# Will this change to a Trainium2 kernel pass its check?

The kernel runs 3 model parts in a row (pe, gru, lumina) on the 8 cores of one Trainium2 chip. It is written with Tile and Bass and kept as a source tree under src/, which a build step joins into one file. The check builds it, runs it in the instruction-level simulator with the race detector on, and compares the outputs with a reference. The source before the change passes.

## The change

~~~diff
--- a/src/common/banks.py
+++ b/src/common/banks.py
@@ -9,11 +9,13 @@
     ("max", (0, 1, 2, 3), "qkv", "att", ("tile", "q", "k")),
     ("score", (4, 5), "att", "att", ()),
     ("out", (6, 7), "att", "att", ()),
-    ("own", (2, 3), "wo", "wo", ()),
-    ("wo", (0, 1, 2, 3), "wo", "wo", ("own",)),
+    ("own", (2, 3), "att", "att", ("max",)),
+    ("wo", (0, 1, 2, 3), "wo", "wo", ()),
+    ("norm_b", (0, 1), "wo", "wo", ("wo",)),
+    ("wo_b", (6,), "wo", "wo", ()),
     ("norm", (4, 5), "wo", "wo", ()),
     ("mod", (7,), "wo", "up", ()),
-    ("warm_wo", (6,), "wo", "wo", ()),
+    ("warm_wo", (3,), "wo", "wo", ("wo",)),
     ("up", (0, 1, 2, 3, 6, 7, 4, 5), "up", "up", ("mod",)),
     ("down", (0, 1, 2, 3), "down", "down", ()),
     ("rows0", (4, 7), "gru_out", "gru_out", ()),
--- a/src/common/norm.py
+++ b/src/common/norm.py
@@ -16,7 +16,13 @@
     k.act.after(k.act, m)
     m = k.act.mark(nc.scalar.activation(out=rstd, in_=ln, func=ACT.Exp, scale=-0.5))
     return m
-def feature_norm(k, x, x_mark, parts, c, sq, ln, rstd, chunks, n, width, eps, banks, out, gain, bias, idle=None):
+def finish(steps):
+    while True:
+        try:
+            next(steps)
+        except StopIteration as end:
+            return end.value
+def feature_norm(k, x, x_mark, parts, c, sq, ln, rstd, chunks, n, width, eps, banks, out, gain, bias):
     nc, sb = k.nc, k.sb
     total = sums(k, parts, banks[0], n)
     mean = sb.bank(banks[0])[:, 0:n].unsqueeze(1).broadcast_to([P, chunks, n])
@@ -27,16 +33,13 @@
         centred[a] = k.dve.mark(
             nc.vector.scalar_tensor_tensor(out=c[:, a:b], in0=mean[:, a:b], scalar=-1.0 / width, in1=x[:, a:b], op0=ALU.mult, op1=ALU.add)
         )
-    if idle:
-        idle(0)
-    for a, b in ((0, half), (half, chunks)):
         k.act.after(k.dve, centred[a])
         m = k.act.mark(nc.scalar.activation(out=sq[:, a:b], in_=c[:, a:b], func=ACT.Square))
         squares += [(sq[:, i], k.act, m) for i in range(a, b)]
+    yield
     total = sums(k, squares, banks[1], n)
-    if idle:
-        idle(1)
     m = root(k, banks[1], n, total, width, eps, ln, rstd)
+    yield
     k.dve.after(k.act, m)
     k.dve.after(k.dve, centred[half])
     scaled = [k.dve.mark(nc.vector.tensor_mul(c[:, a:b], c[:, a:b], rstd.unsqueeze(1).broadcast_to([P, half, n]))) for a, b in ((0, half), (half, chunks))]
@@ -47,22 +50,23 @@
             last = affine(k, line, out[:, i], c[:, i], gain(i), bias(i))
         marks.append((line, last))
     return marks
-def short_norm(k, x_mark, x, xb, c, sq, ln, rstd, chunks, n, width, eps, banks, out, gain, bias, idle, follow):
+def short_norm(k, x_mark, x, xb, c, sq, ln, rstd, chunks, n, width, eps, banks, out, gain, bias, follow):
     nc, sb, half = k.nc, k.sb, chunks // 2
     wide = lambda column: column.unsqueeze(2).broadcast_to([P, column.shape[1], n])
     row = lambda ap, count=chunks: ap.unsqueeze(1).broadcast_to([P, count, n])
     total = sums(k, [(xb[:, i], k.dve, x_mark - 1) for i in range(chunks)], banks[0], n)
-    idle(0)
     k.dve.after(k.pe, total)
     k.dve.after(k.dve, x_mark)
     centred = k.dve.chain(nc.vector.scalar_tensor_tensor(out=c, in0=row(sb.bank(banks[0])[:, 0:n]), scalar=-1.0 / width, in1=x, op0=ALU.mult, op1=ALU.add))
     k.act.after(k.dve, centred)
     squared = k.act.mark(nc.scalar.activation(out=sq, in_=c, func=ACT.Square))
+    yield
     total = sums(k, [(sq[:, i], k.act, squared) for i in range(chunks)], banks[1], n)
-    idle(1)
     m = root(k, banks[1], n, total, width, eps, ln, rstd)
     k.dve.after(k.act, squared)
-    k.dve.chain(nc.vector.tensor_mul(c, c, wide(gain)))
+    gained = k.dve.mark(nc.vector.tensor_mul(c, c, wide(gain)))
+    yield
+    k.dve.after(k.dve, gained)
     k.dve.after(k.act, m)
     for i, part in enumerate((slice(0, half), slice(half, chunks))):
         k.dve.chain(nc.vector.tensor_mul(c[:, part], c[:, part], row(rstd, half)))
--- a/src/gru/layer.py
+++ b/src/gru/layer.py
@@ -6,7 +6,7 @@
     up = k.up_done
     for items, mark in ((load.input_weights(k), up[0]), (load.recurrent_weights(k), up[3]), (between, up[7]), (load.output_weights(k), up[7])):
         for key, out, in_ in items:
-            k.stream.push(key, out, in_, [(k.pe, mark)])
+            k.stream.push(key, out, in_, [(k.pe, mark), (k.dve, k.x2_moved)])
 def small_loads(k, free):
     batch = Batch(k.tc, "gru_small")
     for line, mark in free:
--- a/src/lumina/load.py
+++ b/src/lumina/load.py
@@ -9,9 +9,8 @@
     w, sb = k.ins["lumina_w_o"], k.sb
     return [("l_w_o0", sb.l_w_o[:, 0], w[0:128, :]), ("l_w_o1", sb.l_w_o[0:64, 1], w[128:192, :])]
 def mod_weights(k):
-    sb, src = k.sb, rows(k, "lumina_w_mod")
-    parts = ((sb.l_w_mod1, 768, 256), (sb.l_w_mod0, 0, 640), (sb.l_w_mod2, 640, 128), (sb.l_w_mod3, 1024, 128))
-    return [(f"l_mod{i}", dst[:, :, :], src[:, :, at : at + n]) for i, (dst, at, n) in enumerate(parts)]
+    src = rows(k, "lumina_w_mod")
+    return [(f"l_mod{i}", k.sb.l_w_mod[:, 4 * i : 4 * i + 4], src[:, 4 * i : 4 * i + 4]) for i in range(3)]
 def mlp_weights(k):
     sb, out = k.sb, []
     for key, dst, name in (("l_gate", sb.l_w_gate, "lumina_w_gate"), ("l_up", sb.l_w_up, "lumina_w_up")):
--- a/src/lumina/mod.py
+++ b/src/lumina/mod.py
@@ -16,13 +16,11 @@
     return k.pool.mark(nc.gpsimd.tensor_scalar_mul(sb.l_silu[:, :], sb.l_c0[:, :], 0.5))
 def chunk(k, j, silu):
     nc, sb = k.nc, k.sb
-    w, key, at = {5: (sb.l_w_mod2, "l_mod2", 0), 6: (sb.l_w_mod1, "l_mod0", 0), 7: (sb.l_w_mod1, "l_mod0", 1), 8: (sb.l_w_mod3, "l_mod3", 0)}.get(
-        j, (sb.l_w_mod0, "l_mod1", j)
-    )
     k.pe.after(k.pool, silu)
-    k.stream.wait(k.pe, key)
+    for i in range(3):
+        k.stream.wait(k.pe, f"l_mod{i}")
     for c in range(KC):
-        inst = nc.tensor.matmul(sb.bank(BANK)[:, j : j + 1], lhsT=w[:, c, at * P : (at + 1) * P], rhs=sb.l_silu[:, c : c + 1], start=(c == 0), stop=(c == KC - 1))
+        inst = nc.tensor.matmul(sb.bank(BANK)[:, j : j + 1], lhsT=sb.l_w_mod[:, c, j * P : (j + 1) * P], rhs=sb.l_silu[:, c : c + 1], start=(c == 0), stop=(c == KC - 1))
     return inst
 def columns(k, silu, blocks):
     for j in blocks:
--- a/src/lumina/output.py
+++ b/src/lumina/output.py
@@ -35,9 +35,13 @@
         chunks = slice(6 * half, 6 * half + 6)
         k.pool.after(k.dve, mark)
         k.x.gather(f"h2{'ab'[half]}", sb.l_h2all[:, :, chunks].rearrange("p r c t -> p r (c t)"), sb.l_h2[:, chunks].rearrange("p c t -> p (c t)"), (k.pool, "att1"))
-    norm.short_norm(
+    steps = norm.short_norm(
         k, x2_mark, sb.l_x2[:, :, :], sb.l_x2b[:, :, :], sb.l_c[:, :, :], sb.l_sq2[:, :, :], sb.l_rstd[:, 1], sb.l_rstd[:, 0], KC, OWN, WIDTH,
-        consts.eps(k, EPS), BANKS_NORM, sb.l_h2[:, :, :], sb.l_g2[:, :], mod.vector(k, SHIFT_M, 0, KC), lambda i: warm(k, BANK_SPARE, (4, 8)[i]), gather,
+        consts.eps(k, EPS), BANKS_NORM, sb.l_h2[:, :, :], sb.l_g2[:, :], mod.vector(k, SHIFT_M, 0, KC), gather,
     )
+    for count in (4, 8):
+        next(steps)
+        warm(k, BANK_SPARE, count)
+    norm.finish(steps)
     return x2_mark
 
--- a/src/lumina/plan.py
+++ b/src/lumina/plan.py
@@ -6,10 +6,7 @@
 ROWS = (
     ("l_w_qkv", W0, (P, 12, 576), BF, "down", "l_qkv"),
     ("l_w_o", W0 + 13824, (P, 2, 1536), BF, "down", "l_wo"),
-    ("l_w_mod0", A0 + 29184, (P, 12, 640), BF, "wo", "wo"),
-    ("l_w_mod3", A0 + 44544, (P, 12, 128), BF, "wo", "wo"),
-    ("l_w_mod1", 4096, (P, 12, 256), BF, "att", "wo"),
-    ("l_w_mod2", A0 + 20736, (P, 12, 128), BF, "wo", "wo"),
+    ("l_w_mod", W_DN + 32768, (P, 12, 1152), BF, "att", "wo"),
     ("l_w_gate", W0 + 47616, (P, 12, 512), BF, "gru", "l_ff"),
     ("l_w_up", W0 + 59904, (P, 12, 512), BF, "gru", "l_ff"),
     ("l_w_down", W0 + 72192, (P, 4, 1536), BF, "gru", "l_down"),
--- a/src/main.py
+++ b/src/main.py
@@ -17,7 +17,7 @@
         self.pool, self.sp = Line(tc, nc.gpsimd, "pool"), Line(tc, nc.sync, "sp")
         self.stream, self.x = Stream(tc, self.sp), Exchange(tc, nc)
         self.up_done, self.wo_done, self.down_done, self.cols, self.mod, self.norms, self.send_free = {}, 0, 0, 0, 0, None, 0
-        self.gains = 0
+        self.gains = self.x2_moved = 0
         self.sb = Arena(tc.nc, [*consts.ROWS, *vectors.ROWS, *pe_plan.ROWS, *gru_plan.ROWS, *lumina_plan.ROWS])
         consts.name_matrices(self.sb)
 def input_shard_spec():
--- a/src/pe/attention.py
+++ b/src/pe/attention.py
@@ -83,7 +83,7 @@
     k.pe.after(k.pool, p.blank)
     k.pe.after(k.act, n.copied[TILES - 1])
     return State(k)
-def run(k, p, s):
+def run(k, p, s, after_maxes):
     for i in (1, 2):
         p.turns[i, 1].hold(k.pe)
     for which in range(2):
@@ -104,6 +104,8 @@
             p.late[i]()
         while maxes and len(maxes) > beside - (i + 1) * beside / (len(units) - SPARE):
             maxes.pop(0)()
+            if not maxes:
+                after_maxes()
         if 2 <= i < len(units) + 2:
             job, t, tiles = units[i - 2]
             k.pe.after(k.dve, p.values[2])
--- a/src/pe/layer.py
+++ b/src/pe/layer.py
@@ -32,29 +32,23 @@
     k.pe.after(k.act, projected.tables)
     k.cols = vectors.turn(k, loads.late, project.BANK_SPARE)
     silu = mod.condition(k, (k.pool, k.cols))
-    attention.run(k, projected, s)
+    x_marks = []
+    attention.run(k, projected, s, lambda: x_marks.append(output.own_transposed(k, loads.own, s.max_ring.read[s.max_ring.count - 1])))
     k.sp.after(k.pe, projected.last)
     k.sp.after(k.pe, projected.turns[2, 0].turned)
     k.sp.after(k.dve, projected.turns[2, 0].raw)
     load.own_rows(k, loads.own)
-    for key, out, in_ in (*load.down_weights(k)[4:], *lumina_load.mod_weights(k)[:1]):
+    for key, out, in_ in lumina_load.mod_weights(k):
         k.stream.push(key, out, in_)
-    mod_loads = lumina_load.mod_weights(k)
-    k.x.departed(k.sp, k.x.sent)
-    for (key, out, in_), free in zip(mod_loads[1:3], ((k.pe, s.weighed[2, 1, 9]), (k.dve, s.divided[2, 1]))):
-        k.stream.push(key, out, in_, [free])
-    x_mark = output.own_transposed(k, loads.own, (s.max_ring.read[s.max_ring.count - 1],) * 2)
-    k.stream.push(*mod_loads[3], [(k.dve, x_mark)])
-    warm(k, attention.BANKS_SCORE[1], 7)
-    def idle(i):
-        if i == 0:
-            k.pe.after(k.dve, s.divided[2, 1])
-            mod.columns(k, silu, (6, 7))
-            warm(k, banks.of("warm_wo"), 4)
-        else:
-            k.mod = mod.columns(k, silu, (0, 1, 2, 3, 4, 5, 8))
-            warm(k, banks.of("warm_wo"), 4)
-    h2 = output.run(k, x_mark, s, idle)
+    for h in range(2):
+        k.pe.after(k.dve, s.divided[2, h])
+    def columns(*blocks):
+        def call():
+            k.mod = mod.columns(k, silu, blocks)
+        return call
+    h2 = output.run(k, x_marks[0], (columns(0, 1, 2), columns(3, 4, 5), columns(6, 7, 8)))
+    for key, out, in_ in load.down_weights(k)[4:]:
+        k.stream.push(key, out, in_, [(k.pe, k.mod)])
     tables.use(k, tables.GELU)
     act, x2_mark = mlp.up(k, h2, (mod.BANK, mod.send(k, k.mod, h2)))
     tables.use(k, tables.GATES)
--- a/src/pe/mlp.py
+++ b/src/pe/mlp.py
@@ -23,7 +23,8 @@
             k.up_done[j // 4] = k.pe.n
     bias = sb.v_bdls[:, :].unsqueeze(2).broadcast_to([P, KC, OWN])
     k.dve.after(*ready[-1])
-    return act, k.dve.mark(nc.vector.tensor_tensor(out=sb.pe_x2[:, :, :], in0=sb.pe_x2[:, :, :], in1=bias, op=ALU.add))
+    k.x2_moved = k.dve.mark(nc.vector.tensor_tensor(out=sb.pe_x2[:, :, :], in0=sb.pe_x2e[:, :, :], in1=bias, op=ALU.add))
+    return act, k.x2_moved
 def down(k, act, x2_mark, follow):
     nc, sb = k.nc, k.sb
     y = {}
--- a/src/pe/output.py
+++ b/src/pe/output.py
@@ -1,49 +1,78 @@
 from src.common import banks, consts, norm, vectors
 from src.common.names import ALU, P
 from src.pe.config import EPS, KC, OWN, WIDTH
-BANKS, BANKS_OWN, BANKS_NORM = banks.of("wo"), banks.of("own"), banks.of("norm")
+BANKS, BANK_B, BANKS_OWN, BANKS_NORM, BANKS_NORM_B = (banks.of(name) for name in ("wo", "wo_b", "own", "norm", "norm_b"))
+A, B = slice(0, P), slice(P, OWN)
 def own_transposed(k, batch, free):
     nc, sb = k.nc, k.sb
     batch.done(k.pe)
+    k.pe.after(*free)
     for half in range(2):
         ps = sb.bank_bf(BANKS_OWN[half])[:, 0 : 4 * OWN].rearrange("p (k t) -> p k t", k=4)
-        k.pe.after(*free[half])
         for i in range(4):
             c = 4 * half + i
             nc.tensor.transpose(ps[:, i, 0:P], sb.pe_xo[:, 0, c * P : (c + 1) * P], sb.k_ident[:, :])
             inst = nc.tensor.transpose(ps[:, i, P:OWN], sb.pe_xo[0:32, 1, c * P : (c + 1) * P], sb.k_ident[0:32, 0:32])
         k.dve.after(k.pe, k.pe.mark(inst))
-        mark = k.dve.mark(nc.vector.tensor_copy(sb.pe_xT[:, 4 * half : 4 * half + 4], ps))
+        rows, bias = slice(4 * half, 4 * half + 4), sb.v_bols[:, 4 * half : 4 * half + 4].unsqueeze(2).broadcast_to([P, 4, OWN])
+        k.dve.after(k.pool, k.cols)
+        mark = k.dve.mark(nc.vector.tensor_tensor(out=sb.pe_x2e[:, rows], in0=ps, in1=bias, op=ALU.add))
     return mark
-def run(k, x_mark, attention, idle):
+def first_tokens(k, x_mark):
     nc, sb = k.nc, k.sb
-    bias = sb.v_bols[:, :].unsqueeze(2).broadcast_to([P, KC, OWN])
-    k.dve.after(k.dve, x_mark)
-    k.dve.after(k.pool, k.cols)
-    for h in range(2):
-        k.dve.after(k.pe, attention.weighed[2, h, 9])
-    added = k.dve.mark(nc.vector.tensor_tensor(out=sb.pe_x2[:, :, :], in0=sb.pe_xT[:, :, :], in1=bias, op=ALU.add))
-    for j in range(3):
+    for j in range(2):
         k.x.arrived(k.pe, f"mix{j}")
     for i in range(2):
         k.stream.wait(k.pe, f"w_o{i}")
     k.pe.after(k.dve, x_mark)
+    k.dve.after(k.dve, x_mark)
     read, parts = {}, []
     for m in range(KC):
-        ps = sb.bank(BANKS[m % 4])[:, 0:OWN]
+        ps = sb.bank(BANKS[m % 4])[:, 0:P]
         k.pe.after(k.dve, read.get(m - 4))
         for r in range(KC):
-            inst = nc.tensor.matmul(ps, lhsT=sb.w_o[:, r, m * P : (m + 1) * P], rhs=sb.pe_mixall[:, r], start=(r == 0), stop=(r == KC - 1))
+            inst = nc.tensor.matmul(ps, lhsT=sb.w_o[:, r, m * P : (m + 1) * P], rhs=sb.pe_mixall[:, r, A], start=(r == 0), stop=(r == KC - 1))
         k.dve.after(k.pe, k.pe.mark(inst))
-        k.dve.after(k.dve, added)
-        read[m] = k.dve.mark(
-            nc.vector.scalar_tensor_tensor(out=sb.pe_x2[:, m], in0=ps, scalar=vectors.col(k, "pe_ls_a", m), in1=sb.pe_x2[:, m], op0=ALU.mult, op1=ALU.add)
-        )
+        x = sb.pe_x2e[:, m, A]
+        read[m] = k.dve.mark(nc.vector.scalar_tensor_tensor(out=x, in0=ps, scalar=vectors.col(k, "pe_ls_a", m), in1=x, op0=ALU.mult, op1=ALU.add))
         k.act.after(k.dve, read[m])
-        parts.append((sb.pe_x2b[:, m], k.act, k.act.mark(nc.scalar.copy(sb.pe_x2b[:, m], sb.pe_x2[:, m]))))
-    k.wo_done = k.pe.n
-    return norm.feature_norm(
-        k, sb.pe_x2[:, :, :], read[KC - 1], parts, sb.pe_c[:, :, :], sb.pe_sq[:, :, :], sb.pe_rstd[:, 1], sb.pe_rstd[:, 0], KC, OWN, WIDTH,
-        consts.eps(k, EPS), BANKS_NORM, sb.pe_h2[:, :, :], lambda i: vectors.col(k, "pe_g_m", i), lambda i: vectors.col(k, "pe_b_m", i), idle,
+        parts.append((sb.pe_x2b[:, m, A], k.act, k.act.mark(nc.scalar.copy(sb.pe_x2b[:, m, A], x))))
+    return read[KC - 1], parts
+def last_tokens(k):
+    nc, sb = k.nc, k.sb
+    k.x.arrived(k.pe, "mix2")
+    n = OWN - P
+    ps = sb.bank(BANK_B)[:, 0 : KC * n].rearrange("p (m t) -> p m t", t=n)
+    for m in range(KC):
+        for r in range(KC):
+            w = sb.w_o[:, r, m * P : (m + 1) * P]
+            inst = nc.tensor.matmul(ps[:, m], lhsT=w, rhs=sb.pe_mixall[:, r, B], start=m + r == 0, stop=r == KC - 1, skip_group_check=True)
+    k.wo_done = k.pe.mark(inst)
+    k.dve.after(k.pe, k.wo_done)
+    x, t, scale = sb.pe_x2e[:, :, B], sb.pe_cb[:, :, :], vectors.col(k, "pe_ls_a", 0, KC).unsqueeze(2).broadcast_to([P, KC, n])
+    k.dve.chain(nc.vector.tensor_mul(t, ps, scale))
+    k.dve.mark(nc.vector.tensor_add(sb.pe_x2b[:, :, B], t, x))
+    return k.dve.mark(nc.vector.tensor_add(x, t, x))
+def run(k, x_mark, beside):
+    sb, eps = k.sb, consts.eps(k, EPS)
+    mark, parts = first_tokens(k, x_mark)
+    first = norm.feature_norm(
+        k, sb.pe_x2e[:, :, A], mark, parts, sb.pe_c[:, :, :], sb.pe_sq[:, :, A], sb.pe_rstd[:, 1, A], sb.pe_rstd[:, 0, A], KC, P, WIDTH,
+        eps, BANKS_NORM, sb.pe_h2[:, :, A], lambda i: vectors.col(k, "pe_g_m", i), lambda i: vectors.col(k, "pe_b_m", i),
     )
+    next(first)
+    beside[0]()
+    mark, ready = last_tokens(k), []
+    next(first)
+    last = norm.short_norm(
+        k, mark, sb.pe_x2e[:, :, B], sb.pe_x2b[:, :, B], sb.pe_cb[:, :, :], sb.pe_sq[:, :, B], sb.pe_rstd[:, 1, B], sb.pe_rstd[:, 0, B], KC, OWN - P,
+        WIDTH, eps, BANKS_NORM_B, sb.pe_h2[:, :, B], vectors.col(k, "pe_g_m", 0, KC), vectors.col(k, "pe_b_m", 0, KC), lambda i, m: ready.append((k.dve, m)),
+    )
+    next(last)
+    beside[1]()
+    next(last)
+    marks = norm.finish(first)
+    beside[2]()
+    norm.finish(last)
+    return [marks[0], marks[1], ready[-1]]
 
--- a/src/pe/plan.py
+++ b/src/pe/plan.py
@@ -7,7 +7,7 @@
     ("w_o", W_O, (P, 8, 1024), BF, "start", "wo"),
     ("w_up", W_UP, (P, 8, 8, 512), BF, "start", "up"),
     ("w_dn", W_DN, (P, DN_HEAD, 1024), BF, "start", "down"),
-    ("w_dn_tail", W_DN + DN_HEAD * 2048, (P, 32 - DN_HEAD, 1024), BF, "att", "down"),
+    ("w_dn_tail", W_DN + DN_HEAD * 2048, (P, 32 - DN_HEAD, 1024), BF, "up", "down"),
     ("pe_x", X_TILES, (P, 10, 1024), BF, "start", "qkv"),
     ("pe_hT", A0, (P, 8, 1280), BF, "start", "qkv"),
     ("pe_hn", W_DN + 32768, (P, 4, 1024), BF, "start", "qkv"),
@@ -32,10 +32,11 @@
     ("pe_rl", A0 + 22720, (P, 512), F32, "att", "att"),
     ("pe_mix", A0 + 24768, (P, 8, 160), BF, "att", "wo"),
     ("pe_xo", A0 + 44544, (P, 2, 1024), BF, "att", "att"),
-    ("pe_xT", A0 + 52224, (P, 8, 160), BF, "att", "wo"),
-    ("pe_x2", A0, (P, 8, 160), F32, "wo", "down"),
+    ("pe_x2e", W_QKV, (P, 8, 160), F32, "att", "up"),
+    ("pe_x2", A0, (P, 8, 160), F32, "up", "down"),
     ("pe_x2b", A0 + 5120, (P, 8, 160), BF, "wo", "wo"),
-    ("pe_c", A0 + 7680, (P, 8, 160), F32, "wo", "wo"),
+    ("pe_c", A0 + 7680, (P, 8, 128), F32, "wo", "wo"),
+    ("pe_cb", A0 + 11776, (P, 8, 32), F32, "wo", "wo"),
     ("pe_sq", A0 + 12800, (P, 8, 160), BF, "wo", "wo"),
     ("pe_h2", A0 + 15360, (P, 8, 160), BF, "wo", "up"),
     ("pe_rstd", A0 + 17920, (P, 2, 160), F32, "wo", "wo"),
~~~

## Review

Nothing has been read yet; the change moves mod weights to one tile, splits the wo projection by tokens and re-plans banks. Which files make up src/, and which of them hold the memory plan, the lines and the stream?

~~~text
$ wc -l src/*
     1 src/NAME
   206 src/build.py
    34 src/common/arena.py
    62 src/common/banks.py
    35 src/common/consts.py
    26 src/common/exchange.py
    29 src/common/lines.py
     7 src/common/names.py
    69 src/common/norm.py
    22 src/common/results.py
    50 src/common/rope.py
    13 src/common/sections.py
    52 src/common/softmax.py
     1 src/common/stages.py
    30 src/common/stream.py
     6 src/common/tables.py
    57 src/common/vectors.py
     4 src/common/warm.py
     5 src/gru/config.py
    48 src/gru/layer.py
    18 src/gru/load.py
    43 src/gru/output.py
    25 src/gru/plan.py
    49 src/gru/state.py
    85 src/gru/steps.py
    47 src/lumina/attention.py
    11 src/lumina/config.py
    51 src/lumina/enter.py
    51 src/lumina/fold.py
    20 src/lumina/layer.py
    25 src/lumina/load.py
    59 src/lumina/mlp.py
    44 src/lumina/mod.py
    42 src/lumina/output.py
    77 src/lumina/plan.py
    70 src/lumina/project.py
    29 src/lumina/reduce.py
    36 src/main.py
   116 src/pe/attention.py
    11 src/pe/config.py
   142 src/pe/first.py
    68 src/pe/layer.py
    33 src/pe/load.py
    64 src/pe/mlp.py
    42 src/pe/norm.py
    48 src/pe/output.py
    45 src/pe/plan.py
    84 src/pe/project.py
    66 src/schedule.py
  2258 total
~~~

The listing named src/pe/plan.py with 45 lines, and the diff gives w_dn_tail and pe_x2 other stages and adds pe_x2e and pe_cb there. Which offsets and stages do the other rows of that plan hold?

~~~text
$ cat -n src/pe/plan.py | sed -n '1,45p'
1	from src.common.names import BF, F32, P
2	W_QKV, W_O, W_UP, W_DN, A0 = 4096, 10240, 26624, 92160, 157696
3	X_TILES = W_DN + 45056
4	DN_HEAD = 16
5	ROWS = (
6	    ("w_qkv", W_QKV, (P, 3, 8, P), BF, "start", "qkv"),
7	    ("w_o", W_O, (P, 8, 1024), BF, "start", "wo"),
8	    ("w_up", W_UP, (P, 8, 8, 512), BF, "start", "up"),
9	    ("w_dn", W_DN, (P, DN_HEAD, 1024), BF, "start", "down"),
10	    ("w_dn_tail", W_DN + DN_HEAD * 2048, (P, 32 - DN_HEAD, 1024), BF, "att", "down"),
11	    ("pe_x", X_TILES, (P, 10, 1024), BF, "start", "qkv"),
12	    ("pe_hT", A0, (P, 8, 1280), BF, "start", "qkv"),
13	    ("pe_hn", W_DN + 32768, (P, 4, 1024), BF, "start", "qkv"),
14	    ("pe_qb", A0 + 20736, (P, 2, 2, 512), BF, "start", "qkv"),
15	    ("pe_t1", A0 + 26624, (P, 2, 512), BF, "start", "qkv"),
16	    ("pe_t2", W_DN + 40960, (P, 2, 512), BF, "start", "qkv"),
17	    ("pe_cvb", A0 + 28672, (P, P), F32, "start", "qkv"),
18	    ("pe_qa", A0 + 29184, (P, 2, 1280), BF, "start", "att"),
19	    ("pe_ka", A0 + 34304, (P, 2, 1280), BF, "start", "att"),
20	    ("pe_va", A0 + 39424, (P, 10, 256), BF, "start", "att"),
21	    ("pe_cosT", A0 + 44544, (P, 1280), BF, "start", "qkv"),
22	    ("pe_sinT", A0 + 47104, (P, 1280), BF, "start", "qkv"),
23	    ("pe_mixall", A0 + 49664, (P, 8, 160), BF, "start", "wo"),
24	    ("v_bqkv", A0 + 53504, (1, 3, P), BF, "start", "qkv"),
25	    ("pe_angn", A0 + 52224, (P, 2, 10, 32), BF, "start", "qkv"),
26	    ("pe_angx", W_DN + 43008, (P, 8, 2, 32, 2), BF, "start", "qkv"),
27	    ("pe_PT0", A0, (P, 10, 512), BF, "att", "att"),
28	    ("pe_PT1", A0 + 10240, (P, 10, 512), BF, "att", "att"),
29	    ("pe_m2", A0 + 20480, (P, 2, 4, 2), F32, "att", "att"),
30	    ("pe_m1", A0 + 20608, (P, 2, 4), BF, "att", "att"),
31	    ("pe_ln", A0 + 20672, (P, 512), F32, "att", "att"),
32	    ("pe_rl", A0 + 22720, (P, 512), F32, "att", "att"),
33	    ("pe_mix", A0 + 24768, (P, 8, 160), BF, "att", "wo"),
34	    ("pe_xo", A0 + 44544, (P, 2, 1024), BF, "att", "att"),
35	    ("pe_xT", A0 + 52224, (P, 8, 160), BF, "att", "wo"),
36	    ("pe_x2", A0, (P, 8, 160), F32, "wo", "down"),
37	    ("pe_x2b", A0 + 5120, (P, 8, 160), BF, "wo", "wo"),
38	    ("pe_c", A0 + 7680, (P, 8, 160), F32, "wo", "wo"),
39	    ("pe_sq", A0 + 12800, (P, 8, 160), BF, "wo", "wo"),
40	    ("pe_h2", A0 + 15360, (P, 8, 160), BF, "wo", "up"),
41	    ("pe_rstd", A0 + 17920, (P, 2, 160), F32, "wo", "wo"),
42	    ("pe_hid", A0 + 29184, (P, 32, 160), BF, "up", "down"),
43	    ("pe_y0", A0 + 19200, (P, 8, 160), BF, "down", "l_att"),
44	    ("pe_y0n", A0 + 21760, (P, 2, 1024), BF, "down", "l_qkv"),
45	)
~~~

plan.py puts pe_hn, pe_t2, pe_angx and the first part of pe_x, all ending at qkv, inside the range l_w_mod now takes. Which waits stand before the l_w_mod and pe_xo loads in src/pe/layer.py?

~~~text
$ cat -n src/pe/layer.py | sed -n '1,68p'
1	from src.common import banks, consts, tables, vectors
2	from src.common.lines import Batch
3	from src.common.warm import warm
4	from src.gru import layer as gru_layer
5	from src.lumina import layer as lumina_layer
6	from src.lumina import load as lumina_load
7	from src.lumina import mod
8	from src.pe import attention, first, load, mlp, output, project
9	from src.pe.config import TILES
10	class Loads:
11	    def __init__(self, k):
12	        tc = k.tc
13	        self.early, self.late, self.consts, self.qkv = (Batch(tc, n) for n in ("early", "late", "consts", "qkv"))
14	        self.angles, self.own = Batch(tc, "angles"), Batch(tc, "own")
15	        self.x = [Batch(tc, f"x{t}") for t in range(TILES)]
16	def start(k):
17	    loads = Loads(k)
18	    load.x_and_weights(k, loads.x, loads.qkv)
19	    consts.load(k, loads.consts)
20	    tables.use(k, tables.GATES)
21	    vectors.load_early(k, loads.early)
22	    load.angles(k, loads.angles)
23	    vectors.load_late(k, loads.late)
24	    return loads
25	def run(k):
26	    nc, sb = k.nc, k.sb
27	    loads = start(k)
28	    loads.x[TILES - 1].done(k.sp)
29	    for key, out, in_ in (*load.output_weights(k), *load.up_weights(k), *load.down_weights(k)[:4]):
30	        k.stream.push(key, out, in_)
31	    projected, s = first.run(k, loads)
32	    k.pe.after(k.act, projected.tables)
33	    k.cols = vectors.turn(k, loads.late, project.BANK_SPARE)
34	    silu = mod.condition(k, (k.pool, k.cols))
35	    attention.run(k, projected, s)
36	    k.sp.after(k.pe, projected.last)
37	    k.sp.after(k.pe, projected.turns[2, 0].turned)
38	    k.sp.after(k.dve, projected.turns[2, 0].raw)
39	    load.own_rows(k, loads.own)
40	    for key, out, in_ in (*load.down_weights(k)[4:], *lumina_load.mod_weights(k)[:1]):
41	        k.stream.push(key, out, in_)
42	    mod_loads = lumina_load.mod_weights(k)
43	    k.x.departed(k.sp, k.x.sent)
44	    for (key, out, in_), free in zip(mod_loads[1:3], ((k.pe, s.weighed[2, 1, 9]), (k.dve, s.divided[2, 1]))):
45	        k.stream.push(key, out, in_, [free])
46	    x_mark = output.own_transposed(k, loads.own, (s.max_ring.read[s.max_ring.count - 1],) * 2)
47	    k.stream.push(*mod_loads[3], [(k.dve, x_mark)])
48	    warm(k, attention.BANKS_SCORE[1], 7)
49	    def idle(i):
50	        if i == 0:
51	            k.pe.after(k.dve, s.divided[2, 1])
52	            mod.columns(k, silu, (6, 7))
53	            warm(k, banks.of("warm_wo"), 4)
54	        else:
55	            k.mod = mod.columns(k, silu, (0, 1, 2, 3, 4, 5, 8))
56	            warm(k, banks.of("warm_wo"), 4)
57	    h2 = output.run(k, x_mark, s, idle)
58	    tables.use(k, tables.GELU)
59	    act, x2_mark = mlp.up(k, h2, (mod.BANK, mod.send(k, k.mod, h2)))
60	    tables.use(k, tables.GATES)
61	    for line in (k.act, k.dve):
62	        k.x.departed(line, k.x.sent)
63	    gru_layer.prefetch(k, lumina_load.projection_weights(k))
64	    lumina_layer.prefetch_early(k)
65	    k.gains = mod.gains(k)
66	    entry = gru_layer.Entry(k, gru_layer.small_loads(k, [(k.pe, k.wo_done)]))
67	    angles = lumina_layer.Angles(k)
68	    return mlp.down(k, act, x2_mark, entry.chunk), entry, angles
~~~

The waits of lines 36 to 38 come right before own_rows at line 39; the change puts own_transposed inside attention.run (line 35), ahead of line 39. Does Batch.done in src/common/lines.py take the count reached when it is called, or the whole count?

~~~text
$ cat -n src/common/lines.py | sed -n '1,29p'
1	class Line:
2	    def __init__(self, tc, engine, name):
3	        self.e, self.name = engine, name
4	        self.sem = tc.alloc_semaphore(f"line_{name}")
5	        self.n = 0
6	        self.seen = {}
7	    def mark(self, inst):
8	        inst.then_inc(self.sem, 1)
9	        self.n += 1
10	        return self.n
11	    def chain(self, inst):
12	        value = self.mark(inst)
13	        self.after(self, value)
14	        return value
15	    def after(self, line, value):
16	        if value and self.seen.get(line.name, 0) < value:
17	            self.e.wait_ge(line.sem, value)
18	            self.seen[line.name] = value
19	class Batch:
20	    def __init__(self, tc, name):
21	        self.name, self.sem, self.n = name, tc.alloc_semaphore(f"batch_{name}"), 0
22	    def load(self, engine, out, in_):
23	        engine.dma_start(out=out, in_=in_).then_inc(self.sem, 16)
24	        self.n += 16
25	        return self
26	    def done(self, line):
27	        if line.seen.get(self.name, 0) < self.n:
28	            line.e.wait_ge(self.sem, self.n)
29	            line.seen[self.name] = self.n
~~~

Batch.done waits for the count n reached when it is called, lines 26 to 29, so a Batch with no load yet gives no wait. Hazard one: pe_xo is transposed inside attention.run, ahead of load.own_rows. Which maxes and units does src/pe/attention.py give the loop of attention.run?

~~~text
$ cat -n src/pe/attention.py | sed -n '1,80p'
1	from src.common import banks, softmax, tables
2	from src.common.names import AXIS, P
3	from src.pe.config import CHUNKS, SCALE, TILES
4	PIECES = ((0, 512), (512, 768))
5	BANKS_MAX, BANKS_SCORE, BANKS_OUT, BANKS_EARLY = banks.of("max")[::2], banks.of("score"), banks.of("out"), banks.of("tile")
6	JOBS = [(j, h) for j in range(len(CHUNKS)) for h in range(2)]
7	SPARE = 9
8	EARLY = 2
9	LATER = (1, 3)
10	class State:
11	    def __init__(self, k):
12	        self.max_ring, self.score_ring = softmax.Pass(BANKS_MAX), softmax.Pass(BANKS_SCORE)
13	        self.early_ring = softmax.Pass(BANKS_EARLY)
14	        self.rows, self.scored, self.weighed, self.inverse, self.divided = {}, {}, {}, {}, {}
15	        self.first, self.maxes, row = [], [], None
16	        for i, job in enumerate(JOBS):
17	            first, second, finish = max_units(k, self, job, self.early_ring if i < EARLY else self.max_ring)
18	            self.first += first if i < EARLY else []
19	            units = second if i < EARLY else first + second
20	            self.maxes += [units[0], *([row] if row else []), *units[1:]]
21	            row = finish
22	        self.maxes.append(row)
23	    def early(self, k, count):
24	        for _ in range(count):
25	            self.first.pop(0)()
26	def max_units(k, s, job, ring):
27	    sb, nc = k.sb, k.nc
28	    j, h = job
29	    _, _, t0, n, _, _ = CHUNKS[j]
30	    tiles = n // P
31	    m, marks = sb.pe_m1[:, h, 0:tiles], []
32	    def unit(t, i):
33	        k0, width = PIECES[i]
34	        softmax.max_unit(k, (ring, s.max_ring)[i], sb.pe_qa[:, h, t0 + t * P : t0 + (t + 1) * P], sb.pe_ka[:, h], k0, width, sb.pe_m2[:, h, t, i : i + 1])
35	        if (t, i) == (tiles - 1, 1):
36	            k.dve.after(*s.max_ring.read[s.max_ring.count - 1])
37	            marks.append(k.dve.mark(nc.vector.reduce_max(out=m, in_=sb.pe_m2[:, h, 0:tiles], axis=AXIS.X)))
38	    def finish():
39	        s.rows[job] = softmax.max_rows(k, m, marks[0], tiles, s.max_ring, sb.pe_qa[64:65, h, t0 : t0 + n], k.dve)
40	    return [lambda t=t: unit(t, 0) for t in range(tiles)], [lambda t=t: unit(t, 1) for t in range(tiles)], finish
41	def units_of(job):
42	    tiles = 512 // CHUNKS[job[0]][3]
43	    return [(job, t, tiles) for t in range(0, TILES, tiles)]
44	def score(k, s, job, t, tiles):
45	    sb, (j, h) = k.sb, job
46	    _, _, t0, n, _, _ = CHUNKS[j]
47	    probs = (sb.pe_PT0, sb.pe_PT1)[h]
48	    if t == 0:
49	        k.pe.after(k.dve, s.rows[job])
50	    free = (k.pe, s.weighed.get((j - 1, h, t + tiles - 1)))
51	    keys = [sb.pe_ka[:, h, u * P : (u + 1) * P] for u in range(t, t + tiles)]
52	    s.scored[job, t] = softmax.score_unit(k, s.score_ring, sb.pe_qa[:, h, t0 : t0 + n], keys, n, SCALE, probs[:, t : t + tiles, 0:n], free)
53	def value(k, s, job, t, tiles):
54	    sb, (j, h) = k.sb, job
55	    n = CHUNKS[j][3]
56	    probs = (sb.pe_PT0, sb.pe_PT1)[h]
57	    if t == 0:
58	        k.pe.after(k.dve, s.divided.get((j - 1, h)))
59	    for u in range(t, t + tiles):
60	        s.weighed[j, h, u] = softmax.value_unit(k, sb.bank(BANKS_OUT[h])[:, 0:n], sb.pe_va[:, u, h * P : h * P + P], probs[:, u, 0:n], s.scored[job, t], u == 0, u == TILES - 1)
61	def invert(k, s, job):
62	    sb, (j, h) = k.sb, job
63	    n = CHUNKS[j][3]
64	    mine, sums = softmax.halves(h == 1)
65	    k.act.after(k.pe, s.weighed[j, h, TILES - 1])
66	    k.act.after(k.dve, s.divided.get((j - 1, h)))
67	    k.act.chain(softmax.log(k, sb.pe_ln[mine, 0:n], sb.bank(BANKS_OUT[h])[sums, 0:n]))
68	    s.inverse[job] = k.act.mark(softmax.inverse(k, sb.pe_rl[mine, 0:n], sb.pe_ln[mine, 0:n]))
69	def divide(k, s, job):
70	    sb, (j, h) = k.sb, job
71	    _, _, _, n, each, own = CHUNKS[j]
72	    mine = softmax.halves(h == 1)[0]
73	    src = sb.bank(BANKS_OUT[h])[mine, 0:n].rearrange("p (c w) -> p c w", w=each)
74	    rec = sb.pe_rl[mine, 0:n].rearrange("p (c w) -> p c w", w=each)
75	    k.dve.after(k.act, s.inverse[job])
76	    s.divided[job] = k.dve.mark(k.nc.vector.tensor_mul(sb.pe_mix[mine, :, own : own + each], src, rec))
77	    if h == 1:
78	        k.pool.after(k.dve, s.divided[job])
79	        k.x.scatter(f"mix{j}", sb.pe_mixall[:, :, own : own + each], sb.pe_mix[:, :, own : own + each])
80	def begin(k, p, n):
~~~

own_rows, from src/pe/load.py, comes after attention.run in program order. What does own_rows wait for and on which queue does it start its DMAs?

~~~text
$ cat -n src/pe/load.py | sed -n '1,33p'
1	from concourse import bass
2	from src.pe.config import TILES
3	from src.pe.plan import DN_HEAD
4	def x_and_weights(k, tiles, weights):
5	    names = iter(enumerate(("pe_w_q", "pe_w_k", "pe_w_v")))
6	    for t in range(TILES):
7	        tiles[t].load(k.nc.sync, k.sb.pe_x[:, t], k.ins["pe_x"][t * 128 : (t + 1) * 128, :])
8	        if t in (1, 2, 3):
9	            i, name = next(names)
10	            weights.load(k.nc.sync, k.sb.w_qkv[:, i], k.ins[name][:, :].rearrange("(p k) n -> p k n", k=8))
11	def angles(k, batch):
12	    for i, name in enumerate(("pe_cos", "pe_sin")):
13	        batch.load(k.nc.sync, k.sb.pe_angn[:, i], k.ins[name][:, :].rearrange("(t p) d -> p t d", p=128))
14	def own_rows(k, batch):
15	    nc, sb = k.nc, k.sb
16	    x = k.ins["pe_x"][:, :].rearrange("(i c b) d -> c i b d", c=8, b=16)
17	    mine = x[bass.ds(k.pid, 1)]
18	    batch.load(nc.sync, sb.pe_xo[:, 0], mine[0:1, 0:8].squeeze(0))
19	    batch.load(nc.sync, sb.pe_xo[0:32, 1], mine[0:1, 8:10].squeeze(0))
20	def output_weights(k):
21	    src = k.ins["pe_w_o"][:, :].rearrange("(k p) n -> p k n", p=128)
22	    return [(f"w_o{i}", k.sb.w_o[:, 4 * i : 4 * i + 4], src[:, 4 * i : 4 * i + 4]) for i in range(2)]
23	def up_weights(k):
24	    src = k.ins["pe_w_up"][:, :].rearrange("(k p) (g n) -> p g k n", p=128, n=512)
25	    return [(f"w_up{g}", k.sb.w_up[:, g], src[:, g]) for g in range(8)]
26	def down_weights(k):
27	    src = k.ins["pe_w_down"][:, :].rearrange("(j p) n -> p j n", p=128)
28	    head = DN_HEAD // 4
29	    out = [(f"w_dn{g}", k.sb.w_dn[:, 4 * g : 4 * g + 4], src[:, 4 * g : 4 * g + 4]) for g in range(head)]
30	    for g in range(head, 8):
31	        at = 4 * g - DN_HEAD
32	        out.append((f"w_dn{g}", k.sb.w_dn_tail[:, at : at + 4], src[:, 4 * g : 4 * g + 4]))
33	    return out
~~~

pe_xo is read ahead of its load in the Python order, and by another engine than the one that loads it. Does src/schedule.py reorder instructions, and does it carry any check of reads before writes?

~~~text
$ cat -n src/schedule.py | sed -n '1,66p'
1	from concourse import mybir
2	from src.common import banks, tables
3	from src.common.results import Rows
4	from src.common.sections import passage
5	from src.common.warm import warm
6	from src.gru import layer as gru
7	from src.gru.output import rows as rows_of
8	from src.lumina import enter, fold, plan, project
9	from src.lumina import layer as lumina
10	from src.lumina import mlp as mlp_of_lumina
11	from src.pe import layer as pe
12	from src.pe import mlp
13	def run(k):
14	    with k.tc.manual_schedule(engines={mybir.EngineType.SP}):
15	        stages(k)
16	def stages(k):
17	    sb = k.sb
18	    y0, y1 = Rows(k, "y0", 160, 1024), Rows(k, "y1", 96, 768)
19	    y2 = [Rows(k, f"y2{half}", 32, 768) for half in "ab"]
20	    with passage(k, "trunk", plan.trunk_use(sb.rows), (), (y0, y1)):
21	        y, entry, angles = pe.run(k)
22	        angles.spread(k)
23	        ones, folded, y0_rows = enter.blank(k), fold.Fold(k), mlp.RowsOf(k, y)
24	        g, late = gru.run(k, entry, lambda: lumina.prefetch_late(k), folded, angles.make)
25	        x, free = enter.norm_and_send(k, g, late, lambda: y0_rows.turn(range(4)))
26	        folded.scale()
27	        folded.weights()
28	        last = rows_of(k, sb.l_xT[:, :, :], (k.dve, x), banks.of("rows1_late"), sb.g_y1[:, 1], k.act)
29	        y0_rows.turn(range(4, 8))
30	        wide, narrow = y0_rows.copy()
31	        for line, mark in free:
32	            k.pe.after(line, mark)
33	        project.seed(k, folded, (0,))
34	        k.pe.after(k.act, narrow)
35	        project.seed(k, folded, (1,))
36	        warm(k, banks.of("warm_in"), 5)
37	        enter.blank_rows(k)
38	        k.x.arrived(k.pool, "nall")
39	        y0.send(k, 0, 128, sb.pe_y0n[:, 0], (k.act, wide))
40	        y0.send(k, 128, 32, sb.pe_y0n[0:32, 1], (k.act, narrow))
41	        y1.send(k, 64, 32, sb.g_y1[0:32, 1], (k.act, last))
42	        turns, v = project.run(k, folded, angles.mark, ones)
43	    early = gru.Early(k, g)
44	    with passage(k, "heads", plan.HEADS_USE):
45	        lumina.weigh_heads(k, turns, v, early)
46	    def send_early():
47	        mark = early.rows()
48	        k.x.arrived(k.pool, "att1")
49	        y1.send(k, 0, 64, sb.g_y1[0:64, 0], mark)
50	    with passage(k, "middle", plan.MIDDLE_USE, (y0, y1)):
51	        x2 = lumina.middle(k, x, send_early)
52	        for out in (y0, y1):
53	            out.arrived(k, k.sp)
54	        k.x.arrived(k.sp, "h2b")
55	        warm(k, banks.of("warm_wo2"), 12)
56	        tables.use(k, tables.SILU)
57	    y0.store(k, k.outs[0], 10)
58	    y1.store(k, k.outs[1], 6)
59	    with passage(k, "tail", plan.TAIL_USE, y2[:1], y2[1:]):
60	        mlp_of_lumina.run(k, x2, lambda half, rows, ready: y2[half].send(k, 0, 32, rows, ready))
61	        k.x.departed(k.pool, k.x.sent)
62	        y2[0].arrived(k, k.sp)
63	    y2[0].store(k, k.outs[2], 2, slice(0, 768))
64	    with passage(k, "last", (), y2[1:]):
65	        y2[1].arrived(k, k.sp)
66	    y2[1].store(k, k.outs[2], 2, slice(768, 1536))
~~~

schedule.py line 14 puts all stages under tc.manual_schedule with the SP engine named, and own_rows loads on nc.sync without a wait of its own. Does the loop of attention.run, within lines 80 to 116, run after_maxes before it returns, and is own_rows called anywhere inside it?

~~~text
$ cat -n src/pe/attention.py | sed -n '80,116p'
80	def begin(k, p, n):
81	    for which in range(2):
82	        p.turns[0, which].hold(k.pe)
83	    k.pe.after(k.pool, p.blank)
84	    k.pe.after(k.act, n.copied[TILES - 1])
85	    return State(k)
86	def run(k, p, s):
87	    for i in (1, 2):
88	        p.turns[i, 1].hold(k.pe)
89	    for which in range(2):
90	        k.pe.after(k.act, p.raw[2, which])
91	    k.pe.after(*s.early_ring.read[s.early_ring.count - 1])
92	    tables.use(k, tables.ATTENTION)
93	    maxes = s.maxes
94	    units = [unit for job in JOBS for unit in units_of(job)]
95	    later = {}
96	    for call in p.beside:
97	        maxes.pop(0)()
98	        call()
99	    beside = len(maxes)
100	    for i in range(len(units) + 2 + LATER[-1]):
101	        if i < len(units):
102	            score(k, s, *units[i])
103	        if i in p.late:
104	            p.late[i]()
105	        while maxes and len(maxes) > beside - (i + 1) * beside / (len(units) - SPARE):
106	            maxes.pop(0)()
107	        if 2 <= i < len(units) + 2:
108	            job, t, tiles = units[i - 2]
109	            k.pe.after(k.dve, p.values[2])
110	            value(k, s, job, t, tiles)
111	            if t + tiles == TILES:
112	                later[i + LATER[0]] = lambda job=job: invert(k, s, job)
113	                later[i + LATER[1]] = lambda job=job: divide(k, s, job)
114	        if i in later:
115	            later[i]()
116	    return s
~~~

attention.run pops maxes at line 97 and pops the rest within its loop (lines 105 and 106), and it never loads pe_xo, so own_transposed would be emitted with n of the own Batch at zero. Whether Tile adds waits of its own inside a passage decides if the missing wait for pe_xo is made good. How does src/common/sections.py open a passage, and what does it declare as read and written there?

~~~text
$ cat -n src/common/sections.py | sed -n '1,13p'
1	from contextlib import contextmanager
2	@contextmanager
3	def passage(k, name, uses, rows=(), sends=()):
4	    lines = (k.pe, k.act, k.dve, k.pool) if uses else ()
5	    done = {(r.got, 1): [r.buf[:, :, :]] for r in rows}
6	    if uses:
7	        fin = k.tc.alloc_semaphore(f"fin_{name}")
8	        done[fin, len(lines)] = [*k.sb.whole(uses), *(r.buf[:, :, :] for r in sends)]
9	    with k.tc.tile_critical(name=name, done=done):
10	        yield
11	        for line in lines:
12	            line.after(line, line.n)
13	            line.e.nop().then_inc(fin, 1)
~~~

sections.py puts the trunk in one tile_critical, so order between engines comes from the kernel's own semaphores. When SP reaches own_rows may decide which report fires. What waits does Stream put on SP at each push?

~~~text
$ cat -n src/common/stream.py | sed -n '1,30p'
1	LANES = 6
2	class Stream:
3	    def __init__(self, tc, sp):
4	        self.sp = sp
5	        self.sems = [tc.alloc_semaphore(f"stream_{i}") for i in range(LANES)]
6	        self.count = 0
7	        self.at = {}
8	    def push(self, key, out, in_, free=(), most=LANES):
9	        i, lane = self.count, self.count % LANES
10	        if i >= most:
11	            self.arrived(self.sp, i - most)
12	        for line, mark in free:
13	            self.sp.after(line, mark)
14	        self.sp.e.dma_start(out=out, in_=in_).then_inc(self.sems[lane], 16)
15	        self.at[key] = i
16	        self.count += 1
17	    def pieces(self, key, parts, free=(), most=LANES):
18	        for i, (out, in_) in enumerate(parts):
19	            self.push((key, i), out, in_, free, most)
20	        self.at[key] = self.count - 1, len(parts)
21	    def wait(self, line, key):
22	        last, count = self.at[key] if isinstance(self.at[key], tuple) else (self.at[key], 1)
23	        for i in range(max(last - count + 1, last - LANES + 1), last + 1):
24	            self.arrived(line, i)
25	    def arrived(self, line, i):
26	        lane, value = i % LANES, 16 * (i // LANES + 1)
27	        name = f"stream_{lane}"
28	        if line.seen.get(name, 0) < value:
29	            line.e.wait_ge(self.sems[lane], value)
30	            line.seen[name] = value
~~~

Stream pushes let SP run ahead by six lanes. With which chunks and token counts does src/pe/config.py run the loop of attention.run ahead of own_transposed?

~~~text
$ cat -n src/pe/config.py | sed -n '1,11p'
1	from src.common.names import CORES, P
2	TOKENS, WIDTH, HIDDEN = 1280, 1024, 4096
3	KC = WIDTH // P
4	TILES = TOKENS // P
5	OWN = TOKENS // CORES
6	EPS = 1e-5
7	SCALE = 0.125
8	CHUNKS = ((0, 4, 0, 512, 64, 0), (4, 4, 512, 512, 64, 64), (8, 2, 1024, 256, 32, 128))
9	def by_block(ap, chunk):
10	    _, blocks, at, n, _, _ = chunk
11	    return ap[:, at : at + n].rearrange("p (c i b) -> p i c b", c=CORES, i=blocks)
~~~

config.py line 8 gives token counts 512, 512 and 256, so 10+10+10+10+5+5 = 50 units and, with SPARE 9, maxes empties by i = 40. A second hazard is pe_x2e at offset 4096, alive until stage up, under the later weight loads of the gru part. Where does src/gru/layer.py push its loads, and which free marks does prefetch pass before the new wait on x2_moved?

~~~text
$ cat -n src/gru/layer.py | sed -n '1,48p'
1	from src.common import banks, tables
2	from src.common.lines import Batch
3	from src.common.warm import warm
4	from src.gru import load, output, state, steps
5	def prefetch(k, between):
6	    up = k.up_done
7	    for items, mark in ((load.input_weights(k), up[0]), (load.recurrent_weights(k), up[3]), (between, up[7]), (load.output_weights(k), up[7])):
8	        for key, out, in_ in items:
9	            k.stream.push(key, out, in_, [(k.pe, mark)])
10	def small_loads(k, free):
11	    batch = Batch(k.tc, "gru_small")
12	    for line, mark in free:
13	        k.pool.after(line, mark)
14	    load.small(k, batch)
15	    return batch
16	class Entry:
17	    def __init__(self, k, small):
18	        self.k, self.g, self.small, self.blank = k, steps.Steps(), small, state.blank(k)
19	    def chunk(self, c, mark):
20	        if c == 0:
21	            state.first(self.k, self.g, self.small, self.blank)
22	        self.last = mark
23	def run(k, entry, start, fold, angles):
24	    g, late = entry.g, output.Output(k, 2, 1, banks.of("late"))
25	    def seed():
26	        k.pe.after(k.act, fold.rows)
27	        warm(k, banks.of("warm_gru"), 2)
28	        late.seed()
29	    def beside(parts):
30	        return lambda: [part() for part in parts]
31	    fills = {s: fold.scale for s in range(5)} | {5: fold.keep_shift}
32	    steps.run(k, g, entry.last, {0: start, 4: beside((angles, fold.shift)), 5: seed}, fills)
33	    tables.use(k, tables.ATTENTION)
34	    return g, late
35	class Early:
36	    def __init__(self, k, g):
37	        self.k, self.g = k, g
38	    def make(self):
39	        self.part = output.Output(self.k, 0, 2, (banks.of("early"),))
40	        self.part.seed()
41	        self.made = self.part.add(self.g, 0)
42	    def keep(self):
43	        k = self.k
44	        k.act.after(k.pe, self.made)
45	        self.kept = k.act.mark(k.nc.scalar.copy(k.sb.g_yT[:, :, :], self.part.banks[0]))
46	    def rows(self):
47	        k = self.k
48	        return k.act, output.rows(k, k.sb.g_yT[:, :, :], (k.act, self.kept), banks.of("rows1_early"), k.sb.g_y1[:, 0], k.act)
~~~

gru/layer.py lines 5 to 9 push with PE marks, to which the change adds x2_moved. Does the check report the unordered pe_xo load and transposes as a race, or as a read of another tensor's bytes?

## Verdict

1. The change calls own_transposed from attention.run, but load.own_rows still follows attention.run (layer.py lines 35 and 39).
2. Before, own_rows had set the Batch count to 32, two loads of 16 (load.py lines 18 and 19), so Batch.done made PE wait. Now n is 0 and lines.py lines 26 to 29 emit no wait.
3. SP waits before own_rows on last, turned and raw (layer.py lines 36 to 38), none of them a mark of the new transposes. Inside the tile_critical, order between engines comes from the kernel's own semaphores. The DMA writes to pe_xo and the PE reads are thus unordered.
4. Timing: maxes empties by unit 40 of 50. SP has 2+8+4 = 14 weight pushes ahead and six lanes; it likely issues own_rows before PE transposes. Then the race detector reports. If the load were not issued yet, PE would read pe_cosT's bytes.
5. l_w_mod covers 124928 to 152576, inside the range of w_dn_tail; the same SP waits precede it, and the tail now follows k.mod.
6. pe_x2e lies on w_qkv, whose stage ends at qkv; gru loads gain x2_moved. Their runtime orders, and the token-split norms, were not all read and stay open, with less weight than step 3.

Forecast: data race.

## The check

~~~text
tile_stack_pe_gru_lumina.py: 47 modules, 2131 lines
E   concourse.bass_interp.WorkerRaceCondition: Worker process crashed during simulation: 1 (exit code 1), 2 (exit code 1), 3 (exit code 1), 4 (exit code 1), 5 (exit code 1), 6 (exit code 1), 7 (exit code 1), 8 (exit code 1)
E   Worker 1 raised bass_rust.RaceCondition: Single-core race (core 0)
E   READ(timed_kernel/pe_xo_145) without proper synchronization with prior op WRITE(timed_kernel/pe_xo_145) that updates batch_own to 16, but this READ only waited on batch_own >= 0. The prior op is SDMA packets on HWDGE queue of SP (qSPDynamicHW) engines 0,1,2,3,4,5,6,7 (#44 on engine 0).
E   Prior Instruction I-1479 :  SP DMACopy out=[dt.bfloat16@timed_kernel/pe_xo_145_set:[[2048, 128], [1, 1], [1, 1024]], R64[SP_bcreg0_lo:SP_bcreg0_hi]] in=[dt.bfloat16@pe_x_set:R[SP_tmp_4932][[131072, 8], [1024, 16], [1, 1024]], R64[SP_bcreg0_lo:SP_bcreg0_hi]] queue=qSPDynamicHW mode=Copy oob_is_err=True cce_op=AluOpType.bypass single_packet=False ant_dge_precooked=False  update:S[batch_own]+=16 layer=timed_kernel
E   Current Instruction I-1356 :  PE Matmult wait:S[line_dve]>=98 out=[dt.bfloat16@psum_banks_set+2048:[[8192, 128], [1, 128]]] in=[dt.bfloat16@timed_kernel/k_mats_101_set:[[512, 128], [1, 128]], dt.bfloat16@timed_kernel/pe_xo_145_set:[[2048, 128], [1, 128]]] start_tensor_calc=True stop_tensor_calc=True is_transpose=True tile_size=(128, 128) tile_position=(0, 0)  layer=timed_kernel
E   Prior WRITE AP: PhysicalAccessPattern(ap=[[2048, 128], [1, 1], [1, 1024]], offset=0, dtype=dt.bfloat16, dynamic_ap_info=None, memref='timed_kernel/pe_xo_145', memsetref='timed_kernel/pe_xo_145_set', shape_register=None, bass_ap=None)
E   Current READ AP: PhysicalAccessPattern(ap=[[2048, 128], [1, 128]], offset=0, dtype=dt.bfloat16, dynamic_ap_info=None, memref='timed_kernel/pe_xo_145', memsetref='timed_kernel/pe_xo_145_set', shape_register=None, bass_ap=None)
E   Shadow view of prior WRITE:600
E   Shadow view of current READ:634
E   Prior Instruction Traceback:
E     File "test_sim_stack_pe_gru_lumina.py", line 1161, in test_tile_stack_pe_gru_lumina
E       _rtest()
E     File "test_sim_stack_pe_gru_lumina.py", line 867, in test_tile_stack_pe_gru_lumina
E       _ret = tile_stack_pe_gru_lumina_kernel(tc, ins, outs)
E     File "src/main.py:36, in tile_stack_pe_gru_lumina_kernel
E       schedule__run(k)
E     File "src/schedule.py:15, in schedule__run
E       schedule__stages(k)
E     File "src/schedule.py:21, in schedule__stages
E       y, entry, angles = pe_layer__run(k)
E     File "src/pe/layer.py:40, in pe_layer__run
E       pe_load__own_rows(k, loads.own)
E     File "src/pe/load.py:18, in pe_load__own_rows
E       batch.load(nc.sync, sb.pe_xo[:, 0], mine[0:1, 0:8].squeeze(0))
E     File "src/common/lines.py:23, in load
E       engine.dma_start(out=out, in_=in_).then_inc(self.sem, 16)
E   Current Instruction Traceback:
E     File "test_sim_stack_pe_gru_lumina.py", line 1161, in test_tile_stack_pe_gru_lumina
E       _rtest()
E     File "test_sim_stack_pe_gru_lumina.py", line 867, in test_tile_stack_pe_gru_lumina
E       _ret = tile_stack_pe_gru_lumina_kernel(tc, ins, outs)
E     File "src/main.py:36, in tile_stack_pe_gru_lumina_kernel
E       schedule__run(k)
E     File "src/schedule.py:15, in schedule__run
E       schedule__stages(k)
E     File "src/schedule.py:21, in schedule__stages
E       y, entry, angles = pe_layer__run(k)
E     File "src/pe/layer.py:36, in pe_layer__run
E       pe_attention__run(k, projected, s, lambda: x_marks.append(pe_output__own_transposed(k, loads.own, s.max_ring.read[s.max_ring.count - 1])))
E     File "src/pe/attention.py:108, in pe_attention__run
...
E     File "src/pe/output.py:14, in pe_output__own_transposed
E       nc.tensor.transpose(ps[:, i, 0:common_names__P], sb.pe_xo[:, 0, c * common_names__P : (c + 1) * common_names__P], sb.k_ident[:, :])
E   caused by RuntimeError: in instruction I-1356: OpDebugInfo(OpDebugInfoData { op_name: None, tensorizer_id: None, filename: Some("tile_stack_pe_gru_lumina.py"), lineno: Some(1875), bass_funcname: Some("pe_output__own_transposed"), kernel_name: Some("test_tile_stack_pe_gru_lumina:timed_kernel"), 
E   (The other workers' errors are in this exception's `raised`, and on stderr.)
1 failed
~~~

## Finding the cause

The run gave a data race: the PE transpose waited on batch_own >= 0 against own_rows's DMA write, so the load is emitted after the read. Which exact lines of the changed src/pe/layer.py stand around attention.run and own_rows?

~~~text
$ cat -n src/pe/layer.py | sed -n '25,64p'
25	def run(k):
26	    nc, sb = k.nc, k.sb
27	    loads = start(k)
28	    loads.x[TILES - 1].done(k.sp)
29	    for key, out, in_ in (*load.output_weights(k), *load.up_weights(k), *load.down_weights(k)[:4]):
30	        k.stream.push(key, out, in_)
31	    projected, s = first.run(k, loads)
32	    k.pe.after(k.act, projected.tables)
33	    k.cols = vectors.turn(k, loads.late, project.BANK_SPARE)
34	    silu = mod.condition(k, (k.pool, k.cols))
35	    x_marks = []
36	    attention.run(k, projected, s, lambda: x_marks.append(output.own_transposed(k, loads.own, s.max_ring.read[s.max_ring.count - 1])))
37	    k.sp.after(k.pe, projected.last)
38	    k.sp.after(k.pe, projected.turns[2, 0].turned)
39	    k.sp.after(k.dve, projected.turns[2, 0].raw)
40	    load.own_rows(k, loads.own)
41	    for key, out, in_ in lumina_load.mod_weights(k):
42	        k.stream.push(key, out, in_)
43	    for h in range(2):
44	        k.pe.after(k.dve, s.divided[2, h])
45	    def columns(*blocks):
46	        def call():
47	            k.mod = mod.columns(k, silu, blocks)
48	        return call
49	    h2 = output.run(k, x_marks[0], (columns(0, 1, 2), columns(3, 4, 5), columns(6, 7, 8)))
50	    for key, out, in_ in load.down_weights(k)[4:]:
51	        k.stream.push(key, out, in_, [(k.pe, k.mod)])
52	    tables.use(k, tables.GELU)
53	    act, x2_mark = mlp.up(k, h2, (mod.BANK, mod.send(k, k.mod, h2)))
54	    tables.use(k, tables.GATES)
55	    for line in (k.act, k.dve):
56	        k.x.departed(line, k.x.sent)
57	    gru_layer.prefetch(k, lumina_load.projection_weights(k))
58	    lumina_layer.prefetch_early(k)
59	    k.gains = mod.gains(k)
60	    entry = gru_layer.Entry(k, gru_layer.small_loads(k, [(k.pe, k.wo_done)]))
61	    angles = lumina_layer.Angles(k)
62	    return mlp.down(k, act, x2_mark, entry.chunk), entry, angles
~~~

The bank order of own_transposed rests on the last entry of max_ring.read, so own_transposed is emitted once that entry exists. How do Pass, max_unit and max_rows in src/common/softmax.py set read and count, and on which engine is each read marked?

~~~text
$ cat -n src/common/softmax.py | sed -n '1,52p'
1	from src.common.names import ACT, AXIS, P
2	class Pass:
3	    def __init__(self, banks):
4	        self.banks, self.count, self.written, self.read = banks, 0, {}, {}
5	    def take(self, k):
6	        u = self.count
7	        self.count += 1
8	        if u >= len(self.banks):
9	            k.pe.after(*self.read[u - len(self.banks)])
10	        return u, self.banks[u % len(self.banks)]
11	def max_unit(k, ring, q, keys, k0, n, out):
12	    nc = k.nc
13	    u, bank = ring.take(k)
14	    ps = k.sb.bank(bank, -(-n // 512))
15	    for at in range(0, n, 512):
16	        m = min(512, n - at)
17	        inst = nc.tensor.matmul(ps[:, at : at + m], lhsT=q, rhs=keys[:, k0 + at : k0 + at + m], start=True, stop=True)
18	    ring.written[u] = k.pe.mark(inst)
19	    k.dve.after(k.pe, ring.written[u])
20	    ring.read[u] = (k.dve, k.dve.mark(nc.vector.reduce_max(out=out, in_=ps[:, 0:n], axis=AXIS.X)))
21	def max_rows(k, m, mark, count, ring, q_row, copier):
22	    nc = k.nc
23	    u, bank = ring.take(k)
24	    ps = k.sb.bank(bank)[64:65, 0 : count * P]
25	    k.pe.after(k.dve, mark)
26	    for i in range(count):
27	        inst = nc.tensor.matmul(ps[:, i * P : (i + 1) * P], lhsT=m[:, i : i + 1], rhs=k.sb.k_minus[:, :], start=True, stop=True)
28	    ring.written[u] = k.pe.mark(inst)
29	    copier.after(k.pe, ring.written[u])
30	    copy = nc.scalar.copy if copier is k.act else nc.vector.tensor_copy
31	    ring.read[u] = (copier, copier.mark(copy(q_row, ps)))
32	    return ring.read[u][1]
33	def score_unit(k, ring, q, keys, n, scale, probs, probs_free):
34	    nc = k.nc
35	    u, bank = ring.take(k)
36	    ps = k.sb.bank(bank)[:, 0 : len(keys) * n].rearrange("p (t n) -> p t n", n=n)
37	    for t, tile in enumerate(keys):
38	        inst = nc.tensor.matmul(ps[:, t], lhsT=tile, rhs=q, start=True, stop=True)
39	    ring.written[u] = k.pe.mark(inst)
40	    k.act.after(k.pe, ring.written[u])
41	    k.act.after(*probs_free)
42	    ring.read[u] = (k.act, k.act.mark(nc.scalar.activation(out=probs, in_=ps, func=ACT.Exp, scale=scale)))
43	    return ring.read[u][1]
44	def value_unit(k, out, values, probs, probs_mark, first, last):
45	    k.pe.after(k.act, probs_mark)
46	    return k.pe.mark(k.nc.tensor.matmul(out, lhsT=values, rhs=probs, start=first, stop=last))
47	def halves(odd):
48	    return (slice(64, 128), slice(0, 64)) if odd else (slice(0, 64), slice(64, 128))
49	def log(k, out, sums):
50	    return k.nc.scalar.activation(out=out, in_=sums, func=ACT.Ln)
51	def inverse(k, out, logs):
52	    return k.nc.scalar.activation(out=out, in_=logs, func=ACT.Exp, scale=-1.0)
~~~

If the load moves into attention.run, any other instructions of SP in that loop would stand in a new order with it. Where in src is SP used, through k.sp, nc.sync or the stream, especially in exchange.py?

~~~text
$ grep -rnE 'k\.sp|nc\.sync|stream\.push|stream\.pieces|def scatter|def gather|\.sp\b' src
src/main.py:17:        self.pool, self.sp = Line(tc, nc.gpsimd, "pool"), Line(tc, nc.sync, "sp")
src/main.py:18:        self.stream, self.x = Stream(tc, self.sp), Exchange(tc, nc)
src/pe/layer.py:28:    loads.x[TILES - 1].done(k.sp)
src/pe/layer.py:30:        k.stream.push(key, out, in_)
src/pe/layer.py:37:    k.sp.after(k.pe, projected.last)
src/pe/layer.py:38:    k.sp.after(k.pe, projected.turns[2, 0].turned)
src/pe/layer.py:39:    k.sp.after(k.dve, projected.turns[2, 0].raw)
src/pe/layer.py:42:        k.stream.push(key, out, in_)
src/pe/layer.py:51:        k.stream.push(key, out, in_, [(k.pe, k.mod)])
src/pe/load.py:7:        tiles[t].load(k.nc.sync, k.sb.pe_x[:, t], k.ins["pe_x"][t * 128 : (t + 1) * 128, :])
src/pe/load.py:10:            weights.load(k.nc.sync, k.sb.w_qkv[:, i], k.ins[name][:, :].rearrange("(p k) n -> p k n", k=8))
src/pe/load.py:13:        batch.load(k.nc.sync, k.sb.pe_angn[:, i], k.ins[name][:, :].rearrange("(t p) d -> p t d", p=128))
src/pe/load.py:18:    batch.load(nc.sync, sb.pe_xo[:, 0], mine[0:1, 0:8].squeeze(0))
src/pe/load.py:19:    batch.load(nc.sync, sb.pe_xo[0:32, 1], mine[0:1, 8:10].squeeze(0))
src/gru/layer.py:9:            k.stream.push(key, out, in_, [(k.pe, mark), (k.dve, k.x2_moved)])
src/schedule.py:53:            out.arrived(k, k.sp)
src/schedule.py:54:        k.x.arrived(k.sp, "h2b")
src/schedule.py:62:        y2[0].arrived(k, k.sp)
src/schedule.py:65:        y2[1].arrived(k, k.sp)
src/common/stream.py:4:        self.sp = sp
src/common/stream.py:11:            self.arrived(self.sp, i - most)
src/common/stream.py:13:            self.sp.after(line, mark)
src/common/stream.py:14:        self.sp.e.dma_start(out=out, in_=in_).then_inc(self.sems[lane], 16)
src/common/results.py:22:            k.nc.sync.dma_start(out=dst[i], in_=src[i], cond=k.pid < 1)
src/common/vectors.py:42:    ins, engine = k.ins, k.nc.sync
src/common/exchange.py:14:    def gather(self, key, dst, src, behind=None):
src/common/exchange.py:16:    def scatter(self, key, dst, src, behind=None):
src/lumina/output.py:34:    def gather(half, mark):
src/lumina/layer.py:4:        k.stream.push(key, out, in_, [(k.pe, k.up_done[7])])
src/lumina/layer.py:7:        k.stream.pieces(key, pieces, [(k.pe, k.down_done)], 3)
~~~

The marks that SP waits on, last and those of turns[2, 0], must be set when these waits are emitted; first.py line 134 sets last. Where in src/pe/project.py are turns and raw of a chunk written, and which readers of pe_cosT and pe_sinT do they cover?

~~~text
$ cat -n src/pe/project.py | sed -n '33,84p'
33	class Chunks:
34	    def __init__(self):
35	        self.raw, self.angled, self.turns, self.values = {}, {}, {}, {}
36	def product(k, s, i, chunk, which):
37	    nc, sb = k.nc, k.sb
38	    _, _, t0, n, _, _ = chunk
39	    ps = sb.bank((BANK_Q, BANK_K)[which])[:, 0:n]
40	    k.pe.after(k.act, s.raw.get((i - 1, which)))
41	    for c in range(KC):
42	        inst = nc.tensor.matmul(ps, lhsT=sb.w_qkv[:, which, c], rhs=sb.pe_hT[:, c, t0 : t0 + n], start=(c == 0), stop=(c == KC - 1))
43	    k.act.after(k.pe, k.pe.mark(inst))
44	    k.act.after(k.dve, s.angled.get((i - 2, which)))
45	    s.raw[i, which] = k.act.mark(nc.scalar.activation(out=sb.pe_qb[:, i % 2, which, 0:n], in_=ps, func=ACT.Identity, bias=sb.v_cqk[:, which : which + 1], scale=1.0))
46	def value_product(k, s, i, chunk, tiles):
47	    nc, sb = k.nc, k.sb
48	    _, _, t0, n, _, _ = chunk
49	    ps = sb.bank(BANK_V)[:, 0:n]
50	    k.pe.after(k.dve, s.values.get(i - 1))
51	    for t in tiles:
52	        for c in range(KC):
53	            at = t0 + t * P
54	            inst = nc.tensor.matmul(ps[:, t * P : (t + 1) * P], lhsT=sb.pe_hT[:, c, at : at + P], rhs=sb.w_qkv[:, 2, c], start=(c == 0), stop=(c == KC - 1))
55	    return k.pe.mark(inst)
56	def angled(k, s, i, chunk, tables, which):
57	    sb = k.sb
58	    _, _, t0, n, _, _ = chunk
59	    cols, before = slice(t0, t0 + n), s.turns.get((i - 1, which))
60	    k.dve.after(k.act, tables)
61	    s.angled[i, which] = rope.products(
62	        k, sb.pe_qb[:, i % 2, which, 0:n], (k.act, s.raw[i, which]), sb.pe_cosT[:, cols], sb.pe_sinT[:, cols],
63	        sb.pe_t1[:, which, 0:n], sb.pe_t2[:, which, 0:n], before.turned if before else None,
64	    )
65	def summed(k, s, i, chunk, which, line, bank=None):
66	    sb = k.sb
67	    _, _, t0, n, _, _ = chunk
68	    cols, dst, before = slice(t0, t0 + n), (sb.pe_qa, sb.pe_ka)[which], s.turns.get((i - 1, which))
69	    if before:
70	        before.hold(k.pe)
71	    outs = [(slice(0, 64), dst[0:64, 0, cols], line), (slice(64, 128), dst[0:64, 1, cols], line)]
72	    bank = BANKS_TURN[which] if bank is None else bank
73	    s.turns[i, which] = rope.add(k, s.angled[i, which], bank, n, sb.pe_t1[:, which, 0:n], sb.pe_t2[:, which, 0:n], outs)
74	def values(k, s, i, chunk, mark, bias):
75	    nc, sb = k.nc, k.sb
76	    _, _, t0, n, _, _ = chunk
77	    ps = sb.bank(BANK_V)[:, 0:n].rearrange("p (t f) -> p t f", f=P)
78	    a, tiles = t0 // P, n // P
79	    k.dve.after(k.pe, mark)
80	    k.dve.after(k.act, bias)
81	    for h, at in ((0, 0), (1, 192)):
82	        add = sb.pe_cvb[:, 64 * h : 64 * h + 64].unsqueeze(1).broadcast_to([P, tiles, 64])
83	        inst = nc.vector.tensor_tensor(out=sb.pe_va[:, a : a + tiles, at : at + 64], in0=ps[:, :, 64 * h : 64 * h + 64], in1=add, op=ALU.add)
84	    s.values[i] = k.dve.mark(inst)
~~~

In first.py, last is set by beside and turns[2, 0] by late at i = 0, both ahead of the callback, which comes at i = 39, and the SP uses found lie outside attention.run. Does emitting the SP waits and own_rows inside the callback, ahead of own_transposed, cure the race?

The RaceCondition names a PE read of pe_xo that waited on batch_own >= 0, against the SP DMA write that raises batch_own to 16. The change passes own_transposed to attention.run as a callback (layer.py line 36), which calls it when maxes becomes empty. own_rows is still emitted afterwards, at line 40. Batch.done (lines.py lines 26 to 29) takes the count n at the time of the call; with no load yet, n is 0 and no wait_ge is emitted, while in the old order own_rows had made n equal to 2 x 16 = 32 before own_transposed. The transposes at output.py line 14 can then read before both DMAs are complete. The moved call, without its load, set it off.

~~~diff
--- a/src/pe/layer.py
+++ b/src/pe/layer.py
@@ -33,11 +33,13 @@
     k.cols = vectors.turn(k, loads.late, project.BANK_SPARE)
     silu = mod.condition(k, (k.pool, k.cols))
     x_marks = []
-    attention.run(k, projected, s, lambda: x_marks.append(output.own_transposed(k, loads.own, s.max_ring.read[s.max_ring.count - 1])))
-    k.sp.after(k.pe, projected.last)
-    k.sp.after(k.pe, projected.turns[2, 0].turned)
-    k.sp.after(k.dve, projected.turns[2, 0].raw)
-    load.own_rows(k, loads.own)
+    def own():
+        k.sp.after(k.pe, projected.last)
+        k.sp.after(k.pe, projected.turns[2, 0].turned)
+        k.sp.after(k.dve, projected.turns[2, 0].raw)
+        load.own_rows(k, loads.own)
+        x_marks.append(output.own_transposed(k, loads.own, s.max_ring.read[s.max_ring.count - 1]))
+    attention.run(k, projected, s, own)
     for key, out, in_ in lumina_load.mod_weights(k):
         k.stream.push(key, out, in_)
     for h in range(2):
~~~

The race on pe_xo likely goes away, since PE then waits for batch_own >= 32, and SP waits on marks that PE and DVE reach earlier. The kernel likely passes; a further fault in the token-split norms, whose run was not reached, remains possible.

~~~text
tile_stack_pe_gru_lumina.py: 47 modules, 2133 lines
Relative error of output 0 in the simulator: 2.944e-03
Relative error of output 1 in the simulator: 4.073e-03
Relative error of output 2 in the simulator: 4.555e-03
1 passed
~~~

## Why

The change passes `own_transposed` to `attention.run` in `src/pe/layer.py` as a callback, while `own_rows`, which loads `pe_xo`, is still called after `attention.run`. `Batch.done` in `src/common/lines.py` compares against the count `n` at the moment of its call. That count was still 0, so no wait on `batch_own` was emitted for PE. The changed kernel's run raised a RaceCondition: a PE read of `pe_xo` had waited only on `batch_own` >= 0, against the SP queue's DMA write that updates it to 16. With `own_rows` called inside the callback, ahead of `own_transposed`, the check passed; that patch moved the three SP waits along with the load, so the run does not separate the two.

In these runs, the `pe_xo` transposes raced when `Batch.done` was called before `own_rows` had raised the count, and held when it was called after.

Read before the verdict: src/pe/plan.py:1-45, src/pe/layer.py:1-68, src/common/lines.py:1-29, src/pe/attention.py:1-80, src/pe/load.py:1-33, src/schedule.py:1-66, src/pe/attention.py:80-116, src/common/sections.py:1-13, src/common/stream.py:1-30, src/pe/config.py:1-11, src/gru/layer.py:1-48.
